# Will this change to a Trainium2 kernel pass its check?

The kernel runs 3 model parts in a row (qformer, siglip, santa) on the 8 cores of one Trainium2 chip. It is written with Tile and Bass and kept as a source tree under src/, which a build step joins into one file. The check builds it, runs it in the instruction-level simulator with the race detector on, and compares the outputs with a reference. The source before the change passes.

## The change

~~~diff
--- a/src/santa/layer.py
+++ b/src/santa/layer.py
@@ -9,8 +9,7 @@
         keys.turn(k, s, p, (3, 4, 5, 6))
 def new_tokens(k, p):
     with Section(k, "t_key") as s:
-        projections.new_key(k, s, p)
-        projections.new_value(k, s, p)
+        projections.new_token(k, s, p)
     k.stream.load(k.v_rows, (k.v_rows[:, :], p.v_new[:]), reads=[p.v_new])
     row = k.v_rows[:, :].unsqueeze(0)
     k.stream.load(p.v_nat, (p.v_nat[80:81, :, 3, :], row), reads=[k.v_rows])
--- a/src/santa/plan.py
+++ b/src/santa/plan.py
@@ -16,7 +16,7 @@
         self.res_give, self.res_got = p("t_res_give", [128, 16 * 12], BF), p("t_res_got", [128, 8, 24], BF)
         self.h = Gathered(p, "t_h", CUTS, 12)
         self.q_give, self.q_got = p("t_q_give", [128, 8, 24], BF), p("t_q_got", [128, 16, 24], BF)
-        self.b_k, self.b_q = Carried(p, "c_t_k", 1), Carried(p, "c_t_q", 2)
+        self.b_q, self.h_own = Carried(p, "c_t_q", 2), p("t_h_own", [128, 16, 12], BF)
         self.v_new = p("t_v_new", [12, 128], BF)
         self.pT = p("t_pT", [81, 4, 192], BF)
         self.diag = p("t_diag", [128, 3, 64], BF)
--- a/src/santa/projections.py
+++ b/src/santa/projections.py
@@ -3,23 +3,18 @@
 from src.santa.keys import view
 ALU = mybir.AluOpType
 ACT = mybir.ActivationFunctionType
-def new_key(k, s, p):
+def new_token(k, s, p):
     nc, pe = k.nc, s.pe
-    p.b_q.make(k, s, lambda j, i: p.w_q[j // 8][:, j % 8, 128 * i : 128 * i + 128], 16, "t_b_a", [(0, 2, 128, "t_b_q", 0)], 4)
-    s.dve.wait(p.b_k.make(k, s, lambda j, i: p.w_k[:, j, :], 16, "t_b_a", [(0, 1, 128, "t_b_k", 0)], 6))
     ps = k.arena.bank(2)[:, 0:12]
-    a = pe.did(chain(nc, ps, [(p.w_k[:, j, :], p.h.own(j)) for j in range(16)]))
+    a = pe.did(chain(nc, ps, [(p.w_k[:, j, :], p.h_own[:, j, :]) for j in range(16)]))
     s.dve.wait(a)
-    s.dve.did(nc.vector.tensor_scalar(view(p)[:, :, 320], ps, p.b_k.col(0), None, ALU.add))
-def new_value(k, s, p):
-    nc, pe = k.nc, s.pe
+    s.dve.did(nc.vector.tensor_scalar(view(p)[:, :, 320], ps, k.col("t_b_k"), None, ALU.add))
     ps = k.arena.bank(3)[0:12, 0:128]
-    chain(nc, ps, [(p.h.own(j), p.w_v[:, j, :]) for j in range(16)], stop=False)
-    bias = lambda j: k.col16("t_b_a", j).broadcast_to([128, 12])
-    chain(nc, ps, [(bias(j), p.w_v[:, j, :]) for j in range(16)], start=False, stop=False)
+    chain(nc, ps, [(p.h_own[:, j, :], p.w_v[:, j, :]) for j in range(16)], stop=False)
     a = pe.did(nc.tensor.matmul(ps, lhsT=k.consts.ones[0:1, 0:12], rhs=p.rows[:, 0:128], start=False, stop=True))
     s.act.wait(a)
     s.act.did(nc.scalar.copy(p.v_new[:], ps))
+    p.b_q.make(k, s, lambda j, i: p.w_q[j // 8][:, j % 8, 128 * i : 128 * i + 128], 16, "t_b_a", [(0, 2, 128, "t_b_q", 0)], 4)
 def queries(k, s, p):
     nc = k.nc
     marks = []
--- a/src/santa/residual.py
+++ b/src/santa/residual.py
@@ -10,6 +10,11 @@
         s.hand(give, s.dve.did(nc.vector.tensor_tensor(give[:], scaled, rstd, ALU.mult)))
     fill = [lambda s: tokens(12, 32)]
     layer_norm(k, s, y1T[:, :, 0:12], [first], 9, 7, 12, 1e-5, lambda lo, hi: wide("t_g_a", 12, lo, hi), 1, CUTS, emit, fill)
+    scaled, out = (t[:, 0:192].rearrange("p (j t) -> p j t", t=12) for t in (k.norm.out, k.norm.cen))
+    rstd = k.norm.rstd[:, 0:12].unsqueeze(1).broadcast_to([128, 16, 12])
+    s.dve.did(nc.vector.tensor_tensor(out, scaled, rstd, ALU.mult))
+    s.dve.settle()
+    s.dve.did(nc.vector.tensor_tensor(p.h_own[:], out, wide("t_b_a", 12), ALU.add))
     s.pool.wait(first)
     give = p.res_give[:].rearrange("p (s b i) -> p i s b", b=12, i=2)
     for i, to, src in ((0, slice(0, 5), slice(0, 9, 2)), (0, slice(5, 8), slice(1, 6, 2)), (1, slice(0, 4), slice(1, 8, 2)), (1, slice(4, 8), slice(0, 7, 2))):
--- a/src/schedule.py
+++ b/src/schedule.py
@@ -100,22 +100,23 @@
         santa_load.loads(k, t, st, ("w_v",))
         siglip.out(k, s)
         st.after(s.x[1].all[1])
-        for name, tensor in (("k_past", t.k_nat), ("v_past", t.v_nat)):
-            santa_load.cache(k, name, tensor, st)
+        santa_load.cache(k, "k_past", t.k_nat, st)
         santa_load.loads(k, t, st, ("w_k",))
+        for i in range(2):
+            santa_load.half(k, st, "w_q", t.w_q, i)
         siglip.ffn(k, s)
         santa.turn_keys(k, t)
+        k.x.gather_rows("y0", k.y0_all[:, :], p.y0[:], behind=s.y.got[1])
         st.after(s.y.got[1])
-        for i in range(2):
-            santa_load.half(k, st, "w_q", t.w_q, i)
+        santa_load.half(k, st, "w_o", t.w_o, 0)
         last(k, s, t)
+        st.after(t.h.all[1])
+        santa_load.cache(k, "v_past", t.v_nat, st)
         santa.new_tokens(k, t)
         santa.queries_half(k, t)
         natural(k, "y1_rows", s.y1T, s.y1, 9, (6, 7))
-        k.x.gather_rows("y0", k.y0_all[:, :], p.y0[:], behind=t.q_got)
         st.after(t.q_got)
-        for i in range(2):
-            santa_load.half(k, st, "w_o", t.w_o, i)
+        santa_load.half(k, st, "w_o", t.w_o, 1)
         santa.attention_half(k, t)
         k.x.gather_rows("y1", k.y1_all[:, :], s.y1[:], behind=t.mix_all)
         store(k, k.outs[0], k.y0_all)
~~~

## Review

The diff adds a tile t_h_own, written in src/santa/residual.py from k.norm.out, k.norm.cen and k.norm.rstd after layer_norm, and read in new_token. What does the function around that hunk do, and what does emit hand on?

~~~text
$ cat -n src/santa/residual.py | sed -n '1,60p'
1	from concourse import mybir
2	from src.common.norm import layer_norm
3	from src.santa.plan import CUTS
4	ALU = mybir.AluOpType
5	def enter(k, s, p, y1T, tokens):
6	    nc, wide = k.nc, k.wide
7	    first = tokens(0, 12)
8	    def emit(lo, hi, scaled, rstd):
9	        give = p.h.give[p.h.part(lo)]
10	        s.hand(give, s.dve.did(nc.vector.tensor_tensor(give[:], scaled, rstd, ALU.mult)))
11	    fill = [lambda s: tokens(12, 32)]
12	    layer_norm(k, s, y1T[:, :, 0:12], [first], 9, 7, 12, 1e-5, lambda lo, hi: wide("t_g_a", 12, lo, hi), 1, CUTS, emit, fill)
13	    s.pool.wait(first)
14	    give = p.res_give[:].rearrange("p (s b i) -> p i s b", b=12, i=2)
15	    for i, to, src in ((0, slice(0, 5), slice(0, 9, 2)), (0, slice(5, 8), slice(1, 6, 2)), (1, slice(0, 4), slice(1, 8, 2)), (1, slice(4, 8), slice(0, 7, 2))):
16	        s.pool.settle()
17	        a = s.pool.did(nc.gpsimd.tensor_copy(give[:, i, to, :], y1T[:, src, 0:12]))
18	    s.hand(p.res_give, a)
~~~

These lines show emit writes the h give part from scaled and rstd on s.dve, and line 12 calls layer_norm imported from src.common.norm. In src/common/norm.py, which tiles are out, cen and rstd, in what layout, and which engine writes them per part?

~~~text
$ cat -n src/common/norm.py | sed -n '1,80p'
1	from concourse import mybir
2	from src.common.arena import BF, F32
3	from src.common.matmul import chain
4	ALU = mybir.AluOpType
5	ACT = mybir.ActivationFunctionType
6	class Norm:
7	    def __init__(self, put):
8	        self.cen, self.out, self.sq = put("n_cen", [128, 288], F32), put("n_out", [128, 288], F32), put("n_sq", [128, 288], BF)
9	        self.near, self.rstd = put("n_near", [128, 288], BF), put("n_rstd", [128, 32], F32)
10	    def meet(self, s, bank, *more):
11	        s.dve.meet(self.near, self.cen, self.sq, self.out, self.rstd, bank, *more)
12	        s.act.meet(self.rstd, bank + 1)
13	        s.pool.meet(self.out, self.cen)
14	def total(k, ps, xb, r):
15	    def make(view):
16	        out = r[:] if view is None else view
17	        ins = k.nc.vector.tensor_tensor(out, ps, xb[:], ALU.add)
18	        return (out, ins) if view is None else ins
19	    return make
20	def layer_norm(k, s, x, ready, own, twice, width, eps, gain, bank, cuts, emit, fill=()):
21	    nc, norm, ones = k.nc, k.norm, k.consts.ones
22	    pe, act, dve, pool = s.pe, s.act, s.dve, s.pool
23	    n = own + twice
24	    view = lambda t, m: t[:, 0 : m * width].rearrange("p (j t) -> p j t", t=width)
25	    over = lambda ap, m: ap.unsqueeze(1).broadcast_to([128, m, width])
26	    cen, sq, out, rstd = view(norm.cen, own), view(norm.sq, own), view(norm.out, n), norm.rstd[:, 0:width]
27	    mean, var = (k.arena.bank(b)[:, 0:width] for b in (bank, bank + 1))
28	    fill, near = list(fill), x
29	    if callable(x):
30	        near, total = view(norm.near, own), x
31	        dve.wait(*ready)
32	        pe.wait(dve.did(total(near)))
33	        x, a = total(None)
34	        dve.wait(dve.did(a))
35	    else:
36	        pe.wait(*ready)
37	    if fill:
38	        fill.pop(0)(s)
39	    a = pe.did(chain(nc, mean, [(ones[:], near[:, j, :]) for j in [*range(own), *range(twice)]]))
40	    dve.wait(a)
41	    centered = dve.did(nc.vector.scalar_tensor_tensor(cen, over(mean, own), -1.0 / (128 * n), x, ALU.mult, ALU.add))
42	    pool.wait(centered)
43	    g = pool.did(nc.gpsimd.tensor_tensor(out[:, 0:own, :], cen, gain(0, own), ALU.mult))
44	    if twice:
45	        pool.settle()
46	        g = pool.did(nc.gpsimd.tensor_tensor(out[:, own:n, :], cen[:, 0:twice, :], gain(own, n), ALU.mult))
47	    dve.settle()
48	    a = dve.did(nc.vector.tensor_tensor(sq, cen, cen, ALU.mult))
49	    if fill:
50	        fill.pop(0)(s)
51	    pe.wait(a)
52	    a = pe.did(chain(nc, var, [(ones[:], sq[:, j, :]) for j in [*range(own), *range(twice)]]))
53	    act.wait(a)
54	    a = act.did(nc.scalar.activation(rstd, var, ACT.Ln, scale=1.0 / (128 * n), bias=k.consts.eps(eps)))
55	    act.wait(a)
56	    a = act.did(nc.scalar.activation(rstd, rstd, ACT.Exp, scale=-0.5))
57	    if fill:
58	        fill.pop(0)(s)
59	    dve.wait(a, g)
60	    for lo, hi in zip(cuts, cuts[1:]):
61	        emit(lo, hi, out[:, lo:hi, :], over(rstd, hi - lo))
~~~

src/common/norm.py lines 43-46 and 59 show out filled on pool for chunks 0 to 15, cen read there, and dve waiting for both before emit. The diff calls wide("t_b_a", 12) without bounds. Where are wide, col16, t_b_a, t_g_a, t_b_k and h_own's replaced carriers defined and loaded?

~~~text
$ grep -rnE 'def wide|def col|\bt_b_a\b|\bt_g_a\b|t_b_k|t_b_q|class Gathered|class Carried|def own|h_own|\bb_k\b|\.wide\b|col16' src
src/schedule.py:43:        self.col, self.wide, self.cols, self.col16 = columns.col, columns.wide, columns.cols, columns.col16
src/common/halves.py:4:class Gathered:
src/common/halves.py:16:    def own(self, j):
src/common/vectors.py:29:    def cols(self, name, at, n):
src/common/vectors.py:32:    def col16(self, name, i):
src/common/vectors.py:34:    def col(self, name, i=0, parts=128, start=0):
src/common/vectors.py:37:    def wide(self, name, width, lo=0, hi=None):
src/common/carry.py:5:class Carried:
src/common/carry.py:12:                ins = chain(k.nc, ps[0:rows, i : i + 1], [(w(j, i), k.col16(norm_bias, j)) for j in range(nb)])
src/common/carry.py:19:    def col(self, i, lo=0, hi=128):
src/qformer/layer.py:43:        s.dve.did(k.nc.vector.tensor_tensor(p.xb[:], p.xb[:], k.wide("q_b_co", 32), ALU.add))
src/qformer/inputs.py:17:    return s.dve.did(k.nc.vector.tensor_tensor(p.xb[:], ps, k.wide("q_b_o", 32), ALU.add))
src/qformer/load.py:3:def own_columns(pid):
src/qformer/load.py:9:def own_vectors(k, p, stack, half):
src/qformer/load.py:11:    for name in ("b_k", "b_q"):
src/qformer/load.py:24:def own_weights(k, p):
src/qformer/residual.py:6:    nc, dve, wide = k.nc, s.dve, k.wide
src/santa/projections.py:8:    p.b_q.make(k, s, lambda j, i: p.w_q[j // 8][:, j % 8, 128 * i : 128 * i + 128], 16, "t_b_a", [(0, 2, 128, "t_b_q", 0)], 4)
src/santa/projections.py:9:    s.dve.wait(p.b_k.make(k, s, lambda j, i: p.w_k[:, j, :], 16, "t_b_a", [(0, 1, 128, "t_b_k", 0)], 6))
src/santa/projections.py:13:    s.dve.did(nc.vector.tensor_scalar(view(p)[:, :, 320], ps, p.b_k.col(0), None, ALU.add))
src/santa/projections.py:18:    bias = lambda j: k.col16("t_b_a", j).broadcast_to([128, 12])
src/santa/plan.py:19:        self.b_k, self.b_q = Carried(p, "c_t_k", 1), Carried(p, "c_t_q", 2)
src/santa/load.py:16:    stack.add("t_b_q", i["santa_b_q"][:], 2)
src/santa/load.py:17:    stack.add("t_b_k", i["santa_b_k"][:], 1)
src/santa/residual.py:6:    nc, wide = k.nc, k.wide
src/santa/residual.py:12:    layer_norm(k, s, y1T[:, :, 0:12], [first], 9, 7, 12, 1e-5, lambda lo, hi: wide("t_g_a", 12, lo, hi), 1, CUTS, emit, fill)
src/siglip/residual.py:13:    nc, wide = k.nc, k.wide
src/siglip/residual.py:21:    nc, wide = k.nc, k.wide
~~~

The list placed wide in src/common/vectors.py line 37, Gathered in src/common/halves.py and Carried in src/common/carry.py; the stack entries seen were t_b_q and t_b_k in src/santa/load.py. What do col and wide in src/common/vectors.py return when hi is left out, and what are the types?

~~~text
$ cat -n src/common/vectors.py | sed -n '1,60p'
1	from src.common.arena import BF, F32
2	from src.common.lines import Section
3	class Stack:
4	    def __init__(self, put, name, rows, dtype=BF):
5	        self.rows, self.used, self.at, self.parts = rows, 0, {}, []
6	        self.raw = put(name + "_raw", [rows, 128], dtype)
7	        self.cols, self.cols16 = put(name + "_cols", [128, rows], F32), put(name + "_cols16", [128, rows], BF)
8	    def add(self, name, src, rows, width=128, start=0, spread=None):
9	        if name not in self.at:
10	            n = 4 if spread else rows
11	            self.at[name] = (self.used, n)
12	            self.used += n
13	        first, step = spread or (0, 1)
14	        r0 = self.at[name][0] + first
15	        assert self.used <= self.rows, name
16	        out = self.raw[r0 : r0 + step * (rows - 1) + 1 : step, start : start + width]
17	        self.parts.append((out, src.rearrange("(r w) -> r w", w=width)))
18	    def turn(self, k, s, bank):
19	        ps = k.arena.bank(bank, BF)[:, 0 : self.rows]
20	        a = s.pe.did(k.nc.tensor.transpose(ps, self.raw[:], k.consts.ident[0 : self.rows, 0 : self.rows]))
21	        s.dve.wait(a)
22	        s.dve.did(k.nc.vector.tensor_copy(self.cols16[:], ps))
23	        return s.dve.did(k.nc.vector.tensor_copy(self.cols[:], ps))
24	class Columns:
25	    def __init__(self, *stacks):
26	        self.stacks = stacks
27	    def find(self, name):
28	        return next((st.cols, *st.at[name]) for st in self.stacks if name in st.at)
29	    def cols(self, name, at, n):
30	        cols, c, _ = self.find(name)
31	        return cols[:, c + at : c + at + n]
32	    def col16(self, name, i):
33	        return next(st.cols16[:, st.at[name][0] + i : st.at[name][0] + i + 1] for st in self.stacks if name in st.at)
34	    def col(self, name, i=0, parts=128, start=0):
35	        cols, c, _ = self.find(name)
36	        return cols[start : start + parts, c + i : c + i + 1]
37	    def wide(self, name, width, lo=0, hi=None):
38	        cols, c, rows = self.find(name)
39	        hi = rows if hi is None else hi
40	        return cols[:, c + lo : c + hi].unsqueeze(2).broadcast_to([128, hi - lo, width])
~~~

The same list showed src/schedule.py line 43 binding col, wide and col16, and the diff reorders that file. In what order do the loads, gathers and layers run, which sections do they sit in, and when does the y0 gather get its wait?

~~~text
$ cat -n src/schedule.py | sed -n '50,129p'
50	    with Section(k, "q_end") as sec:
51	        a = qformer.close(k, sec, p)
52	        siglip_residual.enter(k, sec, s, p.y0T, a)
53	    s.x[0].send(k)
54	def last(k, s, t):
55	    with Section(k, "s_end") as sec:
56	        santa_residual.enter(k, sec, t, s.y1T, siglip.close(k, sec, s))
57	    t.h.send(k)
58	    k.x.scatter("t_res", t.res_got[:], t.res_give[:].rearrange("p (s f) -> p s f", s=8))
59	def run(tc, ins, outs):
60	    k = State(tc, ins, outs)
61	    m, st = k.memory, k.stream
62	    p, s, t = QformerPlan(m), SiglipPlan(m), SantaPlan(m)
63	    with tc.manual_schedule():
64	        halves = [*p.x, p.y, *s.x, s.y, t.h]
65	        names = ["k", "v", "mix0", "mix1", "y0", "s_mix", "y1", "t_res", "t_q", "t_mix", "t_y", *[n for h in halves for n in h.names()]]
66	        k.x = Exchanges(k, names, [*p.shared(), *s.shared(), *t.shared(), k.y0_all, k.y1_all])
67	        setup(k, p)
68	        qformer_load.first(k, p, st)
69	        qformer.self_half(k, p)
70	        st.after(p.mix_got[0])
71	        qformer_load.cross(k, p, st)
72	        qformer_load.later_vectors(k, k.stack3)
73	        more_vectors(k, "vectors3", k.nc.sync, k.stack3)
74	        qformer.first_out(k, p)
75	        extra = [*siglip_load.vectors(k, k.stack4), *santa_load.vectors(k, t, k.stack4)]
76	        more_vectors(k, "vectors4", k.nc.sync, k.stack4, extra)
77	        siglip_load.out_rest(k, st)
78	        qformer.cross_queries(k, p)
79	        st.after(p.v)
80	        qformer_load.late(k, p, st)
81	        qformer_load.ffn_weights(k, p, st)
82	        qformer.cross_half(k, p)
83	        st.after(p.mix_got[1])
84	        siglip_load.loads(k, s, st)
85	        qformer.second_out(k, p)
86	        st.after(p.x[1].all[1])
87	        siglip_load.rest_weights(k, s, st)
88	        qformer.ffn(k, p)
89	        pack(k, s)
90	        st.after(p.y.got[1])
91	        siglip_load.out_weights(k, s, st, slice(0, 4))
92	        between(k, p, s)
93	        st.after(s.x[0].all[1])
94	        siglip_load.out_weights(k, s, st, slice(4, 8))
95	        siglip_load.up_weights(k, s, st)
96	        siglip.attention(k, s)
97	        natural(k, "y0_rows", p.y0T, p.y0, 6, (3,))
98	        st.after(s.mix_got)
99	        siglip_load.down_weights(k, s, st)
100	        santa_load.loads(k, t, st, ("w_v",))
101	        siglip.out(k, s)
102	        st.after(s.x[1].all[1])
103	        for name, tensor in (("k_past", t.k_nat), ("v_past", t.v_nat)):
104	            santa_load.cache(k, name, tensor, st)
105	        santa_load.loads(k, t, st, ("w_k",))
106	        siglip.ffn(k, s)
107	        santa.turn_keys(k, t)
108	        st.after(s.y.got[1])
109	        for i in range(2):
110	            santa_load.half(k, st, "w_q", t.w_q, i)
111	        last(k, s, t)
112	        santa.new_tokens(k, t)
113	        santa.queries_half(k, t)
114	        natural(k, "y1_rows", s.y1T, s.y1, 9, (6, 7))
115	        k.x.gather_rows("y0", k.y0_all[:, :], p.y0[:], behind=t.q_got)
116	        st.after(t.q_got)
117	        for i in range(2):
118	            santa_load.half(k, st, "w_o", t.w_o, i)
119	        santa.attention_half(k, t)
120	        k.x.gather_rows("y1", k.y1_all[:, :], s.y1[:], behind=t.mix_all)
121	        store(k, k.outs[0], k.y0_all)
122	        store(k, k.outs[1], k.y1_all)
123	        santa.out_half(k, t)
124	        santa.store(k, t, outs[2])
125	        k.x.close()
~~~

wide with no hi spans every row of its stack entry in natural order, as F32, and col gives one F32 column. schedule.py lines 111-112 put new_tokens in a separate Section after last. The vectors file imports Section from src.common.lines: does opening or closing a Section make PE wait for dve's write of t_h_own, and what does settle do?

~~~text
$ cat -n src/common/lines.py | sed -n '1,80p'
1	import re
2	class Line:
3	    def __init__(self, engine, sem, psum):
4	        self.engine, self.sem, self.psum, self.n = engine, sem, psum, 0
5	    def did(self, ins):
6	        ins.then_inc(self.sem, 1)
7	        self.n += 1
8	        return self, self.n
9	    def wait(self, *marks):
10	        for line, n in marks:
11	            self.engine.wait_ge(line.sem, n)
12	    def meet(self, *tensors):
13	        tensors = [self.psum[t] if isinstance(t, int) else t for t in tensors]
14	        self.engine.clobber_nop([self.engine.lower_ap(t[:]) for t in tensors])
15	        self.engine.drain()
16	    def settle(self):
17	        if self.n:
18	            self.engine.wait_ge(self.sem, self.n)
19	class Section:
20	    def __init__(self, k, name):
21	        self.k, self.name, self.done, self.handed = k, name, {}, set()
22	        nc, psum = k.nc, k.arena.psum
23	        engines = {"pe": nc.tensor, "act": nc.scalar, "dve": nc.vector, "pool": nc.gpsimd}
24	        self.pe, self.act, self.dve, self.pool = (Line(e, k.sems[n], psum) for n, e in engines.items())
25	        self.lines = self.pe, self.act, self.dve, self.pool
26	    def hand(self, tensor, *marks):
27	        tensor = self.k.arena.psum[tensor] if isinstance(tensor, int) else tensor
28	        for line, n in marks:
29	            self.done.setdefault((line.sem, n), []).append(tensor[:])
30	        self.handed.add(tensor.name)
31	    def counted(self, sem, total, *tensors):
32	        self.done[(sem, total)] = [t[:] for t in tensors]
33	        self.handed.update(t.name for t in tensors)
34	    def __enter__(self):
35	        self.guard = self.k.tc.tile_critical(name=self.name, done=self.done)
36	        self.guard.__enter__()
37	        return self
38	    def __exit__(self, kind, value, trace):
39	        if kind is None:
40	            tensors = self.k.arena.tensors
41	            for line in self.lines:
42	                if not line.n:
43	                    continue
44	                body = " ".join(str(i) for i in self.k.nc.cur_bb.bb.instructions if str(i.engine) == str(line.engine.engine))
45	                named = dict.fromkeys(re.findall(r"sym_ap\(([^)]*)\)", body))
46	                rest = [tensors[n][:] for n in named if n in tensors and n not in self.handed]
47	                self.done.setdefault((line.sem, line.n), []).extend(rest)
48	        return self.guard.__exit__(kind, value, trace)
~~~

Lines 39-47 of src/common/lines.py put arena tensors named in dve instructions, other than those handed, into done at dve's last count. Open hazards: placement of t_h_own and the w_q, w_o, v_past loads; the gather's behind count; row order of t_b_a; banks 2, 3, 4. Where are the tiles placed, and where are after and gather_rows defined?

~~~text
$ grep -rnE 'c_t_k|t_h_own|t_w_[qkvo]|t_v_nat|t_k_nat|t_res_give|n_cen|class (Memory|Arena|Stream|Exchanges|SantaPlan)|def (gather_rows|after|cache|half|loads|bank|load|settle|send|names)\b|behind' src
src/schedule.py:24:class Memory:
src/schedule.py:115:        k.x.gather_rows("y0", k.y0_all[:, :], p.y0[:], behind=t.q_got)
src/schedule.py:120:        k.x.gather_rows("y1", k.y1_all[:, :], s.y1[:], behind=t.mix_all)
src/common/norm.py:8:        self.cen, self.out, self.sq = put("n_cen", [128, 288], F32), put("n_out", [128, 288], F32), put("n_sq", [128, 288], BF)
src/common/halves.py:9:    def names(self):
src/common/halves.py:19:    def send(self, k):
src/common/halves.py:26:    def names(self):
src/common/halves.py:28:    def send(self, k, i):
src/common/arena.py:6:class Arena:
src/common/arena.py:28:    def bank(self, i, dtype=F32):
src/common/lines.py:16:    def settle(self):
src/common/stream.py:7:class Stream:
src/common/stream.py:14:    def load(self, tensor, *parts, reads=(), run=RUN, queue=None):
src/common/stream.py:24:    def after(self, buffer):
src/common/exchange.py:2:class Exchanges:
src/common/exchange.py:19:    def gather_rows(self, name, got, given, behind):
src/common/exchange.py:21:        gpsimd.keepalive_nop([gpsimd.lower_ap(behind[:])])
src/qformer/load.py:28:def half(k, st, name, pair, i, run=RUN):
src/santa/plan.py:8:        self.w_k, self.w_v = p("t_w_k", [128, 16, 128], BF), p("t_w_v", [128, 16, 128], BF)
src/santa/plan.py:13:        self.k_nat, self.v_nat = p("t_k_nat", [80, 12, 4, 128], BF), p("t_v_nat", [81, 12, 4, 128], BF)
src/santa/plan.py:16:        self.res_give, self.res_got = p("t_res_give", [128, 16 * 12], BF), p("t_res_got", [128, 8, 24], BF)
src/santa/plan.py:19:        self.b_k, self.b_q = Carried(p, "c_t_k", 1), Carried(p, "c_t_q", 2)
src/santa/load.py:3:def cache(k, name, t, st):
src/santa/load.py:6:def loads(k, p, st, names, queue=None):
src/santa/load.py:10:def half(k, st, name, pair, i, queue=None):
src/build.py:158:def load(name):
src/siglip/load.py:5:def loads(k, p, st):
~~~

Those lines put class Memory at src/schedule.py line 24, class Arena in src/common/arena.py and gather_rows in src/common/exchange.py line 19, which issues on gpsimd with a nop over behind. How does Memory place a tile: by a table, by order or by lifetime?

~~~text
$ cat -n src/schedule.py | sed -n '1,49p'
1	from src.common.arena import BF, F32, Arena
2	from src.common.attend import Scratch
3	from src.common.consts import Consts
4	from src.common.exchange import Exchanges
5	from src.common.lines import Section
6	from src.common.norm import Norm
7	from src.common.rows_out import natural, store
8	from src.common.setup import more_vectors, setup
9	from src.common.stream import Stream
10	from src.common.warm import Warm
11	from src.common.vectors import Columns, Stack
12	from src.qformer import layer as qformer
13	from src.qformer import load as qformer_load
14	from src.qformer.plan import Plan as QformerPlan
15	from src.santa import layer as santa
16	from src.santa import load as santa_load
17	from src.santa import residual as santa_residual
18	from src.santa.plan import Plan as SantaPlan
19	from src.siglip import layer as siglip
20	from src.siglip import load as siglip_load
21	from src.siglip import residual as siglip_residual
22	from src.siglip.pack import pack
23	from src.siglip.plan import Plan as SiglipPlan
24	class Memory:
25	    def __init__(self, a):
26	        self.kept = a.region("kept", 25 * 1024)
27	        self.early = a.region("early", 42752)
28	        self.outs = a.region("outs", 24576)
29	        self.siglip = a.region("siglip", 29120)
30	        self.siglip_out = a.region("siglip_out", 20736)
31	        self.work = a.region("work", 62 * 1024)
32	        self.last = self.work.again(36 * 1024)
33	class State:
34	    def __init__(self, tc, ins, outs):
35	        self.tc, self.nc, self.ins, self.outs = tc, tc.nc, ins, outs
36	        self.arena = Arena(self.nc)
37	        self.memory = m = Memory(self.arena)
38	        put = m.kept.put
39	        self.sems = {n: tc.alloc_semaphore("line_" + n) for n in ("pe", "act", "dve", "pool")}
40	        self.consts, self.norm, self.attn = Consts(self, put), Norm(put), Scratch(put)
41	        self.stack, self.stack2, self.stack3, self.stack4 = (Stack(put, f"stack{i}", n) for i, n in enumerate((3, 19, 39, 100)))
42	        columns = Columns(self.stack, self.stack2, self.stack3, self.stack4)
43	        self.col, self.wide, self.cols, self.col16 = columns.col, columns.wide, columns.cols, columns.col16
44	        self.stream, self.warm = Stream(self), Warm(put, BF)
45	        self.y0_all = self.nc.dram_tensor("y0_all", [256, 768], BF)
46	        self.y1_all = self.nc.dram_tensor("y1_all", [256, 1152], BF)
47	        self.v_rows = self.nc.dram_tensor("v_rows", [12, 128], BF)
48	        self.w_rest = self.nc.dram_tensor("w_rest", [128, 1152], BF)
49	def between(k, p, s):
~~~

Memory cuts regions at lines 26-32, with work.again overlaying a second region last on work; the norm tiles sit in kept. The diff's tile goes in through p in src/santa/plan.py. In which region does each t_ tile lie there, in what order, and what follows t_h_own?

~~~text
$ cat -n src/santa/plan.py | sed -n '1,60p'
1	from src.common.arena import BF, F32
2	from src.common.carry import Carried
3	from src.common.halves import Gathered
4	CUTS = (0, 8, 16)
5	class Plan:
6	    def __init__(self, m):
7	        p = m.early.again().put
8	        self.w_k, self.w_v = p("t_w_k", [128, 16, 128], BF), p("t_w_v", [128, 16, 128], BF)
9	        self.w_q, self.w_o = ([p(f"t_{n}{i}", [128, 8, 256], BF) for i in range(2)] for n in ("w_q", "w_o"))
10	        p = m.kept.put
11	        self.rows = p("t_rows", [1, 128 + 256], BF)
12	        p = m.outs.again().put
13	        self.k_nat, self.v_nat = p("t_k_nat", [80, 12, 4, 128], BF), p("t_v_nat", [81, 12, 4, 128], BF)
14	        p = m.last.put
15	        self.kT = p("t_kT", [128, 12 * 321 + 48], BF)
16	        self.res_give, self.res_got = p("t_res_give", [128, 16 * 12], BF), p("t_res_got", [128, 8, 24], BF)
17	        self.h = Gathered(p, "t_h", CUTS, 12)
18	        self.q_give, self.q_got = p("t_q_give", [128, 8, 24], BF), p("t_q_got", [128, 16, 24], BF)
19	        self.b_k, self.b_q = Carried(p, "c_t_k", 1), Carried(p, "c_t_q", 2)
20	        self.v_new = p("t_v_new", [12, 128], BF)
21	        self.pT = p("t_pT", [81, 4, 192], BF)
22	        self.diag = p("t_diag", [128, 3, 64], BF)
23	        self.mix_give, self.mix_all = p("t_mix_give", [128, 192], BF), p("t_mix_all", [128, 8, 192], BF)
24	        self.y, self.y_all = p("t_y", [96, 256], BF), p("t_y_all", [96, 8, 256], BF)
25	    def shared(self):
26	        return [self.res_got, *self.h.all, self.q_got, self.mix_all, self.y_all]
~~~

t_h_own lies in last, the overlay of work; w_q and w_o lie in early's overlay, v_nat in outs's. The diff moves w_q ahead of siglip.ffn and w_o half 0 ahead of last. By src/siglip/plan.py, imported at schedule.py line 23, which SigLIP tiles lie in early, outs and work?

~~~text
$ cat -n src/siglip/plan.py | sed -n '1,60p'
1	from src.common.arena import BF, F32
2	from src.common.attend import Rings
3	from src.common.carry import Carried
4	from src.common.halves import Gathered, Scattered
5	CUTS = (0, 5, 9)
6	ATTEND = Rings(rows=(0, 1, 7), shifted=(2, 3), sums=(5,), outputs=(6, 4))
7	class Plan:
8	    def __init__(self, m):
9	        p = m.siglip.put
10	        self.w_qkv = p("s_w_qkv", [128, 9, 4, 108], BF)
11	        self.w_up = p("s_w_up", [128, 9, 512], BF)
12	        self.w_down = p("s_w_down", [128, 4, 1152], BF)
13	        p = m.early.again(24576).put
14	        self.w_raw = [p(f"s_raw_{n}", [128, 9, 144], BF) for n in ("q", "k", "v")]
15	        self.up_rest, self.down_rest = p("s_up_rest", [128, 9, 208], BF), p("s_down_rest", [104, 2, 1152], BF)
16	        p = m.siglip_out.put
17	        self.w_o = [p("s_w_o0", [128, 4, 1152], BF), p("s_w_o1", [128, 5, 1152], BF)]
18	        p = m.kept.put
19	        self.y1T = p("s_y1T", [128, 9, 32], BF)
20	        self.y1 = p("s_y1", [32, 1152], BF)
21	        p = m.work.again().put
22	        x0 = Gathered(p, "s_x0", CUTS, 32)
23	        self.x = [x0, Gathered(p, "s_x1", CUTS, 32, x0.give)]
24	        self.mix_got = p("s_mix_got", [128, 9, 32], BF)
25	        self.b_pack, self.b_up, self.b_rest = Carried(p, "c_s_pack", 4), Carried(p, "c_s_up", 4), Carried(p, "c_s_rest", 2)
26	        self.qk = p("s_qk", [108, 4, 256], BF)
27	        self.v = p("s_v", [128, 2, 144], BF)
28	        self.mix_give, self.ext_give = p("s_mix_give", [128, 8, 32], BF), p("s_ext_give", [40, 8, 32], BF)
29	        self.r = p("s_r", [128, 9, 32], F32)
30	        self.xb = p("s_xb", [128, 9, 32], F32)
31	        self.hid, self.hid_rest = p("s_hid", [128, 4, 256], BF), p("s_hid_rest", [104, 2, 32], BF)
32	        self.y = Scattered(p, "s_y", (0, 6, 9))
33	    def shared(self):
34	        return [*self.x[0].all, *self.x[1].all, self.mix_got, *self.y.got]
~~~

SigLIP's early tiles start at offset 24576. santa's six weights of 4096 bytes (16*128*2 or 8*256*2) end at 24576, so they miss them. Still open: QFormer tiles there, and where p.y0 lies while the gather moves ahead of last. From schedule.py line 14, what does src/qformer/plan.py place at early 8192-20480?

~~~text
$ cat -n src/qformer/plan.py | sed -n '1,60p'
1	from src.common.arena import BF, F32
2	from src.common.attend import Rings
3	from src.common.carry import Carried
4	from src.common.halves import Gathered, Scattered
5	SELF = Rings(rows=(0, 1), shifted=(2, 3), sums=(5,), outputs=(4,))
6	CROSS = Rings(rows=(0, 1), shifted=(2, 3), sums=(5,), outputs=(4, 6))
7	MEMORY = (6, 5)
8	CUTS = (0, 3, 6)
9	class Plan:
10	    def __init__(self, m):
11	        p = m.early.put
12	        self.x_nat = [p("x_nat0", [96, 768], BF), p("x_nat1", [80, 768], BF), p("x_nat2", [80, 768], BF)]
13	        self.x_own = p("x_own", [32, 768], BF)
14	        self.mem_nat = p("mem_nat", [128, 1408], BF)
15	        self.w_ck, self.w_cv = ([p(f"{n}{half}", [128, 11, 384], BF) for half in (0, 1)] for n in ("w_ck", "w_cv"))
16	        p = m.outs.put
17	        self.w_o, self.w_co = (p(n, [128, 8, 768], BF) for n in ("w_o", "w_co"))
18	        p = m.kept.put
19	        self.y0T = p("y0T", [128, 6, 32], BF)
20	        self.y0 = p("y0", [32, 768], BF)
21	        p = m.work.put
22	        self.w_q, self.w_k, self.w_v, self.w_cq = (p(n, [128, 6, 128], BF) for n in ("w_q", "w_k", "w_v", "w_cq"))
23	        self.w_up = p("w_up", [128, 6, 384], BF)
24	        self.w_down = p("w_down", [128, 3, 768], BF)
25	        self.xT = p("xT", [128, 6, 256], BF)
26	        self.memT = p("memT", [128, 11, 128], BF)
27	        self.row_v, self.rows = p("q_row_v", [1, 128], BF), p("q_rows", [1, 768 * 2], BF)
28	        self.masked_bias = p("masked_bias", [128, 2], F32)
29	        self.b_cq, self.b_up = Carried(p, "c_b_cq", 1), Carried(p, "c_b_up", 3)
30	        self.qz = p("qz", [128, 3, 128], BF)
31	        self.kT = p("kT", [128, 8, 128], BF)
32	        self.v = p("v", [128, 8, 128], BF)
33	        self.kT_self = p("kT_self", [128, 256], BF)
34	        self.v_self = p("v_self", [128, 2, 128], BF)
35	        self.k_give, self.v_give = p("k_give", [128, 8, 128], BF), p("v_give", [128, 8, 128], BF)
36	        self.mix_give = p("mix_give", [128, 8, 32], BF)
37	        self.mix_got = [p(f"mix_got{n}", [128, 8, 32], BF) for n in (0, 1)]
38	        self.xb = p("xb", [128, 6, 32], F32)
39	        self.r = p("r", [128, 6, 32], F32)
40	        x0 = Gathered(p, "x0", CUTS, 32)
41	        self.x = [x0, Gathered(p, "x1", CUTS, 32, x0.give)]
42	        self.hid = p("hid", [128, 3, 256], BF)
43	        self.y = Scattered(p, "y", (0, 4, 6))
44	    def shared(self):
45	        return [self.kT, self.v, *self.mix_got, *self.x[0].all, *self.x[1].all, *self.y.got]
~~~

early holds QFormer inputs and w_ck, w_cv; y0 and y0T lie in kept, off the w_q and w_o overlay. Still open: the moved y0 gather. In src/common/exchange.py, what does gather_rows issue on gpsimd, which semaphore counts it, and can it block or race with t.h's exchange behind it?

~~~text
$ cat -n src/common/exchange.py | sed -n '1,70p'
1	ALL = [list(range(8))]
2	class Exchanges:
3	    def __init__(self, k, names, shared):
4	        self.k = k
5	        self.manager = k.tc.collective(replica_groups=ALL, shared_outs=[t[:] for t in shared], sems=len(names))
6	        self.c = self.manager.__enter__()
7	        self.sem = dict(zip(names, self.c.sems))
8	    def _send(self, name, got, given, **pattern):
9	        inc = self.c.remote_dma_broadcast_einops(got, given, remote_sem=self.sem[name], **pattern)
10	        self.c.wait_inc(self.sem[name], inc, acquire=[got])
11	    def scatter_heads(self, name, got, given, rest):
12	        inc = self.c.remote_dma_broadcast_einops(got[:, 0:8, :], given[:], remote_sem=self.sem[name], rearrange="R p S f -> S p R f")
13	        for h in range(2):
14	            out, src = got[64 * h : 64 * h + 64, 8, :], rest[32 * h : 32 * h + 8, :, :]
15	            inc += self.c.remote_dma_broadcast_einops(out, src, remote_sem=self.sem[name], rearrange="R p S f -> S (R p) f")
16	        self.c.wait_inc(self.sem[name], inc, acquire=[got[:]])
17	    def gather(self, name, got, given):
18	        self._send(name, got, given, repeat="R p f -> S p R f")
19	    def gather_rows(self, name, got, given, behind):
20	        gpsimd = self.k.nc.gpsimd
21	        gpsimd.keepalive_nop([gpsimd.lower_ap(behind[:])])
22	        self._send(name, got, given, repeat="R p f -> S (R p) f")
23	    def scatter(self, name, got, given):
24	        self._send(name, got, given, rearrange="R p S f -> S p R f")
25	    def close(self):
26	        self.manager.__exit__(None, None, None)
~~~

gather_rows puts a nop over behind on gpsimd, then broadcasts on a semaphore of its own name and calls wait_inc on it with acquire=[got]; its lines show no count shared with t.h. Whether gpsimd blocks there stays open, as do src/common/stream.py, src/common/carry.py, src/santa/load.py and Tile's section waits, none read. Does the changed kernel pass the check?

## Verdict

1. The change builds a biased t_h_own on dve, uses it for the new key and value, moves loads of w_q, w_o and v_past, and sends y0 earlier. 2. Norm scratch: norm.py line 59 makes dve wait for act's rstd and pool's last product, the last pool read of cen there, before cen is overwritten; settle (lines.py 16-18) orders the second operation. 3. Bias: the old col16 row j paired with w_k chunk j; wide (vectors.py 37-40) gives row j to t_h_own chunk j. 4. PE's read of t_h_own crosses from s_end to t_key: lines.py 39-47 add it to done at dve's final count. That Tile waits on it is likely; its code was not read. 5. Memory: santa weights fill early 0-24576 and SigLIP's begin at 24576 (siglip/plan.py 13); below 24576 lie QFormer inputs and w_ck (w_cv starts at 25856), likely finished by then. y0 is in kept. t_h_own (16*12*2 = 384 bytes) lies in last, from 36 KiB of work; that it fits is likely, halves.py being unread. 6. Exchange: y0 has its own semaphore (exchange.py 7-10); its nop follows s.y.got[1], sent before, so a deadlock is unlikely but open. 7. Open: v_past on the stream queue after t.h.all[1], and b_q.make on bank 4. The weightiest risk is the scratch reuse in item 2, which comes out ordered.

Forecast: passes.

## The check

~~~text
tile_stack_qformer_siglip_santa.py: 45 modules, 1533 lines
Relative error of output 0 in the simulator: 3.476e-03
Relative error of output 1 in the simulator: 4.519e-03
Relative error of output 2 in the simulator: 5.263e-03
1 passed
~~~

## What the pass rests on

The check passed with relative errors up to 5.263e-03. The change adds one dve.settle() between the write of k.norm.cen and its read, both on dve. Do the docs or the library say whether an engine's own back-to-back instructions need a semaphore wait before a dependent read, and what the race detector reports?

~~~text
$ grep -rnE 'same engine|same-engine|RaceCondition|in flight on|pipelin' docs
(library or docs, not printed)
~~~

In docs/trainium-docs/engines/02-vector-engine.md, line 313 says that the drain after a vector operation is no visibility fence, and line 325 warns that it is not what makes a read after a write on one engine safe. The vector stale reads measured there are for trn2 in the default relaxed ordering mode, with two consecutive vector operations and no semaphore between them. On the detector's report, those lines were silent. Does taking settle out between the product into k.norm.cen and the addition that reads it make the check fail?

In src/santa/residual.py the new code writes the product into k.norm.cen on dve and the next dve instruction reads it to add t_b_a into p.h_own. s.dve.settle() makes dve wait on its own line semaphore until that write is complete. Without it only issue order on one engine is left, which does not order the completed write before the read, so the race detector should report a data race between the two dve instructions on n_cen.

~~~diff
--- a/src/santa/residual.py
+++ b/src/santa/residual.py
@@ -13,7 +13,6 @@
     scaled, out = (t[:, 0:192].rearrange("p (j t) -> p j t", t=12) for t in (k.norm.out, k.norm.cen))
     rstd = k.norm.rstd[:, 0:12].unsqueeze(1).broadcast_to([128, 16, 12])
     s.dve.did(nc.vector.tensor_tensor(out, scaled, rstd, ALU.mult))
-    s.dve.settle()
     s.dve.did(nc.vector.tensor_tensor(p.h_own[:], out, wide("t_b_a", 12), ALU.add))
     s.pool.wait(first)
     give = p.res_give[:].rearrange("p (s b i) -> p i s b", b=12, i=2)
~~~

The run should fail with a RaceCondition from the race detector on n_cen between two dve tensor_tensor instructions of section s_end, the write of the product and the read by the addition.

~~~text
tile_stack_qformer_siglip_santa.py: 45 modules, 1532 lines
E   concourse.bass_interp.WorkerRaceCondition: Worker process crashed during simulation: 2 (exit code 1), 8 (exit code 1)
E   Worker 2 raised bass_rust.RaceCondition: Single-core race (core 1)
E   READ(timed_kernel/n_cen_98) without proper synchronization with prior op WRITE(timed_kernel/n_cen_98) which is DVE instruction #129, but this READ is only synchronized with DVE instructions through #126.
E   Prior Instruction I-2326 : DVE TensorTensor out=[dt.float32@timed_kernel/n_cen_98_set:[[288, 128], [1, 192]]] in=[dt.float32@timed_kernel/n_out_99_set:[[288, 128], [1, 192]], dt.float32@timed_kernel/n_rstd_102_set:[[32, 128], [0, 16], [1, 12]]] op=AluOpType.mult  update:S[line_dve]++1 layer=timed_kernel
E   Current Instruction I-2327 : DVE TensorTensor out=[dt.bfloat16@timed_kernel/t_h_own_222_set:[[192, 128], [1, 192]]] in=[dt.float32@timed_kernel/n_cen_98_set:[[288, 128], [1, 192]], dt.float32@timed_kernel/stack3_cols_117_set+80:[[100, 128], [1, 16], [0, 12]]] op=AluOpType.add  update:S[line_dve]++1 layer=timed_kernel
E   Prior WRITE AP: PhysicalAccessPattern(ap=[[288, 128], [1, 192]], offset=0, dtype=dt.float32, dynamic_ap_info=None, memref='timed_kernel/n_cen_98', memsetref='timed_kernel/n_cen_98_set', shape_register=None, bass_ap=None)
E   Current READ AP: PhysicalAccessPattern(ap=[[288, 128], [1, 192]], offset=0, dtype=dt.float32, dynamic_ap_info=None, memref='timed_kernel/n_cen_98', memsetref='timed_kernel/n_cen_98_set', shape_register=None, bass_ap=None)
E   Shadow view of prior WRITE:410
E   Shadow view of current READ:410
E   Prior Instruction Traceback:
E     File "test_sim_stack_qformer_siglip_santa.py", line 1161, in test_tile_stack_qformer_siglip_santa
E       _rtest()
E     File "test_sim_stack_qformer_siglip_santa.py", line 867, in test_tile_stack_qformer_siglip_santa
E       _ret = tile_stack_qformer_siglip_santa_kernel(tc, ins, outs)
E     File "src/main.py:12, in tile_stack_qformer_siglip_santa_kernel
E       schedule__run(tc, ins, outs)
E     File "src/schedule.py:112, in schedule__run
E       schedule__last(k, s, t)
E     File "src/schedule.py:56, in schedule__last
E       santa_residual__enter(k, sec, t, s.y1T, siglip_layer__close(k, sec, s))
E     File "src/santa/residual.py:15, in santa_residual__enter
E       s.dve.did(nc.vector.tensor_tensor(out, scaled, rstd, santa_residual__ALU.mult))
E   Current Instruction Traceback:
E     File "test_sim_stack_qformer_siglip_santa.py", line 1161, in test_tile_stack_qformer_siglip_santa
E       _rtest()
E     File "test_sim_stack_qformer_siglip_santa.py", line 867, in test_tile_stack_qformer_siglip_santa
E       _ret = tile_stack_qformer_siglip_santa_kernel(tc, ins, outs)
E     File "src/main.py:12, in tile_stack_qformer_siglip_santa_kernel
E       schedule__run(tc, ins, outs)
E     File "src/schedule.py:112, in schedule__run
E       schedule__last(k, s, t)
E     File "src/schedule.py:56, in schedule__last
E       santa_residual__enter(k, sec, t, s.y1T, siglip_layer__close(k, sec, s))
E     File "src/santa/residual.py:16, in santa_residual__enter
E       s.dve.did(nc.vector.tensor_tensor(p.h_own[:], out, wide("t_b_a", 12), santa_residual__ALU.add))
E   caused by RuntimeError: in instruction I-2327: OpDebugInfo(OpDebugInfoData { op_name: None, tensorizer_id: None, filename: Some("tile_stack_qformer_siglip_santa.py"), lineno: Some(1183), bass_funcname: Some("santa_residual__enter"), kernel_name: Some("test_tile_stack_qformer_siglip_santa:timed_kernel"), 
E   (The other workers' errors are in this exception's `raised`, and on stderr.)
1 failed
~~~

## Why

In src/santa/residual.py, dve writes the product into n_cen, s.dve.settle() waits on line_dve for dve's own count, and dve then adds t_b_a and writes t_h_own. The changed kernel passed. With that settle removed, worker 2 raised RaceCondition: the read of n_cen was synchronized with DVE only through #126, while the write was #129. That run isolates this wait alone. The runs do not isolate the wait for act and pool at src/common/norm.py line 59, PE's read of t_h_own in t_key, the tile placements, or the moved loads and y0 gather.

In these runs, dve's read of n_cen after dve's own write held with a settle between them, as at src/common/norm.py line 47 before and after the change, and raced where the settle in residual.py was taken out.

Read before the verdict: src/santa/residual.py:1-60, src/common/norm.py:1-80, src/common/vectors.py:1-60, src/schedule.py:50-129, src/common/lines.py:1-80, src/schedule.py:1-49, src/santa/plan.py:1-60, src/siglip/plan.py:1-60, src/qformer/plan.py:1-60, src/common/exchange.py:1-70.
